# Will this change to a Trainium2 kernel pass its check?

The kernel runs 3 model parts in a row (eva02, sana, gemma270) on the 8 cores of one Trainium2 chip. It is written with Tile and Bass and kept as a source tree under src/, which a build step joins into one file. The check builds it, runs it in the instruction-level simulator with the race detector on, and compares the outputs with a reference. The source before the change passes.

## The change

~~~diff
--- a/src/common/env.py
+++ b/src/common/env.py
@@ -18,7 +18,7 @@
                              late=[("s_b_mup8", 3, 120, lambda: hand_bias(s, self.pid))])
         self.rows = RowBias(tc, arena, "rows", "rows", 0, 2176, [
             ("e_b_gate", 0, 0, e("b_gate")), ("e_b_up", 32, 0, e("b_up")), ("e_b_o", 64, 0, e("b_o")), ("s_b_o", 64, 1024, s("b_o")), ("e_b_down", 96, 0, e("b_down"))])
-        self.pid = None
+        self.pid = self.pid_dve = None
         self.normed, self.kv, self.spread = None, None, {}
         self.sems, self.norms = {}, {n: scratch(arena, n, 4160 + 256 * i) for i, n in enumerate(NORMS)}
     def sem(self, name):
--- a/src/common/exchange.py
+++ b/src/common/exchange.py
@@ -39,6 +39,14 @@
         for rank, route in self._arms():
             if rank:
                 self._send(name, slot(rank), in_, route(rank))
+    def from_last(self, name, out, in_):
+        for rank, route in self._arms():
+            core = route.__defaults__[1]
+            if rank == 7:
+                for r in range(8):
+                    self._send(name, out, in_, route(7 ^ r))
+            inc = bin(get_cc_xor_peer_info(core - rank + 7, 7 ^ rank).peer_dma_mask).count("1")
+            self.cc.wait_inc(self.sem[name], inc, acquire=[out])
     def on_first(self, name, out, announce=True):
         for rank, route in self._arms():
             if rank == 0:
@@ -48,7 +56,7 @@
                     self.cc.wait_inc(self.sem[name], total, acquire=[out])
                 yield core
 def buffers(t):
-    return [t[n][:] for n in ("b0", "b1", "b2", "b3", "own", "h2T_par", "stat_all", "part_in", "hT_s_par", "every", "h16_all", "h2T_s_par", "part_s_in", "x_in", "x2_all", "r_all", "parts")]
+    return [t[n][:] for n in ("b0", "b1", "b2", "b3", "own", "h2T_par", "stat_all", "part_in", "hT_s_par", "every", "rows16", "h2T_s_par", "part_s_in", "x_in", "x2_all", "r_all", "parts")]
 def opened(tc, t, rows):
     return tc.collective(replica_groups=GROUPS, shared_outs=buffers(t) + [r[:, :] for r in rows], sems=len(NAMES))
 
--- a/src/eva02/mixing.py
+++ b/src/eva02/mixing.py
@@ -6,7 +6,8 @@
 class Mixing:
     def __init__(self, env, s, t, pairs):
         self.s, self.t, self.nc, self.ar, self.c, self.pairs = s, t, env.nc, env.arena, env.consts, pairs
-        self.odd = env.nc.vector.partition_id() % 2
+        env.pid_dve = env.nc.vector.partition_id()
+        self.odd = env.pid_dve % 2
         self.at, self.exps, self.p_read, self.rec_read = {}, {}, {}, []
         self.paired = dict.fromkeys((10, 11, 12, 13))
     def dots(self, n, pair=None):
--- a/src/gemma270/hand.py
+++ b/src/gemma270/hand.py
@@ -1,31 +1,45 @@
+import concourse.bass as bass
 from src.common.linear import accumulate
 from src.common.ops import ADD, FN, MULT, SUB, X
 from src.gemma270.config import MASK
 from src.sana.config import EIGHTH, HAND_TILES
-UP, DOWN = 6, 7
+TURN, UP, DOWN = 4, 6, 7
 ROWS = slice(0, EIGHTH // HAND_TILES)
-def collect(env, s, t, ready):
-    for w in ready:
-        s.dve.wait(*w)
-    s.hold(s.dve, s.dve.sig(env.nc.vector.tensor_copy(t["h16"][:], t["h2T_s"][:, :, 112:128])), t["h16"])
-def split_residual(env, s, t):
-    nc, x = env.nc, t["x3"][:, 0:640]
+def own_columns(env, s, t, up):
+    off = env.pid_dve // 2 * EIGHTH
+    for k in range(9):
+        n = up[0][0] + k // 2
+        if k % 2 == 0:
+            s.dve.wait_dma(*env.stream.landed(n))
+        c = s.dve.sig(env.nc.vector.tensor_copy(t["w_up8"][:, k, :], env.stream.peek(n)[:, k % 2, bass.ds(off, EIGHTH)]))
+        if k % 2 or k == 8:
+            s.hold(s.dve, c, env.stream.slot(n))
+    return c
+def turn(env, s, t):
+    nc, ar, v = env.nc, env.arena, env.vec_b
+    for k in range(9):
+        x = nc.tensor.transpose(ar.bank16(TURN)[:, k * 16:k * 16 + 16], t["rows16"][:, k * 128:k * 128 + 128], env.consts.ident[0:16, 0:16])
+    s.dve.wait(s.pe, s.pe.sig(x))
+    g, b = (v.cols[:, v.col[n]:v.col[n] + 9].unsqueeze(2).to_broadcast([128, 9, 16]) for n in ("s_g_m", "s_b_m"))
+    n = s.dve.sig(nc.vector.tensor_tensor(out=t["h16_g"][:], in0=ar.bank16(TURN)[:, 0:144].rearrange("p (k c) -> p k c", k=9), in1=g, op=MULT))
+    s.hold(s.dve, n, ar.pairs[2])
+    s.dve.wait(s.dve, n)
+    s.pe.wait(s.dve, s.dve.sig(nc.vector.tensor_tensor(out=t["h16"][:], in0=t["h16_g"][:], in1=b, op=ADD)))
+    x = t["x3"][:, 0:640]
     n = s.dve.sig(nc.vector.tensor_copy(t["x3h"][:], x))
     s.dve.wait(s.dve, n)
-    return s.dve.sig(nc.vector.tensor_tensor(out=t["x3l"][:], in0=x, in1=t["x3h"][:], op=SUB))
-def up(env, s, t, residual):
+    s.dve.sig(nc.vector.tensor_tensor(out=t["x3l"][:], in0=x, in1=t["x3h"][:], op=SUB))
+def up(env, s, t, ready):
     nc, ar, v = env.nc, env.arena, env.vec_b
-    load, w = env.stream.take(s)
+    s.pe.wait(s.dve, ready)
     for i in range(HAND_TILES):
         cols = slice(i * ROWS.stop, (i + 1) * ROWS.stop)
-        pairs = [(w[:, k, cols], t["h16_all"][:, 7, k * 16:k * 16 + 16]) for k in range(9)]
+        pairs = [(t["w_up8"][:, k, cols], t["h16"][:, k, :]) for k in range(9)]
         x = accumulate(nc, s, ar.bank(UP)[ROWS, i * 16:i * 16 + 16], pairs)
-    p = s.pe.sig(x)
-    env.stream.give(s, load, p)
-    s.act.wait(s.pe, p)
+    s.act.wait(s.pe, s.pe.sig(x))
     for i in range(HAND_TILES):
         a = s.act.sig(nc.scalar.activation(out=t["hid8"][ROWS, i, :], in_=ar.bank(UP)[ROWS, i * 16:i * 16 + 16], func=FN.Gelu_apprx_tanh, bias=v("s_b_mup8", i)[ROWS], scale=1.0))
-    s.pe.wait(s.dve, residual)
+    s.pe.wait(s.dve, s.dve.n)
     for m in range(5):
         for x in ("x3h", "x3l"):
             nc.tensor.matmul(ar.bank(DOWN)[:, m * 16:m * 16 + 16], t[x][:, m * 128:m * 128 + 128], env.consts.last[:], start=m == 0 and x == "x3h", stop=False)
@@ -44,7 +58,7 @@
     n = s.dve.sig(env.nc.vector.tensor_copy(t["part16"][:], src))
     s.hold(s.dve, n, t["part16"])
     s.hold_all([(s.act, hid), (s.dve, n)], ar.pairs[3])
-    s.uses(*(t[x] for x in ("h16_all", "x3h", "x3l", "hid8")))
+    s.uses(*(t[x] for x in ("rows16", "w_up8", "h16_g", "h16", "x3h", "x3l", "hid8")))
     s.reads(env.consts.last)
 def gather_tokens(env, s, t):
     src = t["x_in"][:].rearrange("p r c -> p c r")
@@ -70,5 +84,6 @@
         s.pool.sig(nc.gpsimd.tensor_scalar(out=t["mask"][:, 4 * b:4 * b + 4], in0=col, scalar1=MASK, scalar2=-MASK, op0=MULT, op1=ADD))
     n = s.pool.sig(nc.gpsimd.memset(t["k_new"][:], 0.0))
     s.uses(v.cols, t["turn_c"], t["mask"], t["k_new"], c.last)
+    s.reads(c.last_f)
     return n
 
--- a/src/sana/layer.py
+++ b/src/sana/layer.py
@@ -15,10 +15,9 @@
         return [turner.got[k]]
     p = mlp.up(env, s, t["h2T_s"], loads, (0, 1, 2), range(FIRST_STEPS), before=turn)
     s.hold_all(turner.got[-3:], t["h2T_s"])
-    hand.collect(env, s, t, turner.got[-3:])
     mlp.keep_residual(env, s, t, p)
     env.nc.scalar.preload_act_table_set("gelu_apprx_tanh_and_others")
-    s.uses(*(t[n] for n in ("xh_s", "hT_s", "every", "qT", "bd", "mix_s", "mixT", "rden", "y")))
+    s.uses(*(t[n] for n in ("hT_s", "every", "qT", "bd", "mix_s", "mixT", "rden", "y")))
     s.reads(env.consts.half, env.vec_b.cols, env.rows.tile)
     return loads
 def enter_section(env, t, ex, loads):
@@ -37,13 +36,15 @@
     return loads
 def hand_section(env, t, ex, up):
     with env.lanes.section("s_hand") as s:
-        residual, hid = hand.split_residual(env, s, t), []
+        w, hid = hand.own_columns(env, s, t, up), []
         def between(k):
-            if k == 6:
+            if k == 4:
+                hand.turn(env, s, t)
+            if k == 5:
                 env.stream.lift("h2_s", s, s.pe, s.pe.n)
             if k == 7:
                 up.append(env.stream.take(s))
-                hid.append(hand.up(env, s, t, residual))
+                hid.append(hand.up(env, s, t, w))
         n = mlp.up(env, s, t["h2T_s"], up, (0, 1, 2), range(FIRST_STEPS, 9), after=between)
         hand.down(env, s, t, hid[0])
         own = mlp.gelu(env, s, t, 0, (0, 1, 2), n)
@@ -58,7 +59,7 @@
     with env.lanes.section("s_up") as s:
         down = []
         def between(k):
-            if k == 2:
+            if k == 0:
                 env.stream.lift("tokens", s, s.pe, s.pe.n)
         keys = env.stream.reserve()
         par = mlp.gelu(env, s, t, 1, (3, 4, 5), mlp.up(env, s, t["h2T_s_par"], up, (3, 4, 5), range(9), give=True, after=between))
--- a/src/sana/loads.py
+++ b/src/sana/loads.py
@@ -8,9 +8,8 @@
 def hand_bias(s, pid):
     return s("b_mup")[eighth(pid)].rearrange("(k p) -> k p", k=HAND_TILES)
 def hand_loads(g, env):
-    up = lambda: g("w_mup")[:, eighth(env.pid)].rearrange("(k p) c -> p k c", k=9)
     down = lambda: g("w_mdown")[eighth(env.pid), 0:640].rearrange("(i p) c -> p i c", i=HAND_TILES)
-    return [Load((9, EIGHTH), [(lambda v: v, up)]), Load((HAND_TILES, 640), [(lambda v: v[0:EIGHTH // HAND_TILES], down)])]
+    return [Load((HAND_TILES, 640), [(lambda v: v[0:EIGHTH // HAND_TILES], down)])]
 def loads(g):
     kv = [(lambda v, i=i: v[:, i], by_rows(g(n), 6, 9)) for i, n in enumerate(("w_k", "w_v"))]
     rest = [(lambda v, f=f, pick=pick: f(pick(v)), src) for pick, parts in kv for f, src in parts]
--- a/src/sana/mlp.py
+++ b/src/sana/mlp.py
@@ -28,6 +28,7 @@
 def second_norm(env, s, t, norm):
     nc, ar, xh, v = env.nc, env.arena, t["xh_s"], env.vec_b
     q = [norm.apply(xh[:, cols(n)], ar.bank(5 + n)[:, 0:CHUNK]) for n in range(3)]
+    s.hold(*q[2], xh)
     tiles = [(xh[:, k * 128:k * 128 + 128], q[k // 3], v("s_g_m", k), v("s_b_m", k), t["h2T_s"][:, k, :]) for k in range(9)]
     return Turner(nc, s, ar, env.consts.ident, tiles, [3, 4], lanes=(s.act, s.dve))
 def keep_residual(env, s, t, p):
--- a/src/sana/plan.py
+++ b/src/sana/plan.py
@@ -18,9 +18,11 @@
     "x3h": ([128, 640], BF16, "work", 6400),
     "x3l": ([128, 640], BF16, "work", 7680),
     "hid8": ([128, 3, 16], BF16, "work", 8960),
-    "h16": ([128, 9, 16], BF16, "land", 17664),
-    "part16": ([128, 8, 5, 2], F32, "land", 17952),
-    "h16_all": ([128, 8, 144], BF16, "land", 0),
+    "w_up8": ([128, 9, 360], BF16, "work", 11104),
+    "h16_g": ([128, 9, 16], F32, "work", 9088),
+    "h16": ([128, 9, 16], BF16, "work", 9664),
+    "part16": ([128, 8, 5, 2], F32, "land", 17664),
+    "rows16": ([16, 1152], BF16, "land", 0),
     "x_in": ([128, 8, 10], F32, "land", 2304),
     "every": ([128, 8, 165], BF16, "land", 6336),
     "hT_s_par": ([128, 9, 128], BF16, "land", 8992),
--- a/src/schedule.py
+++ b/src/schedule.py
@@ -47,7 +47,7 @@
         sana_layer.enter_section(env, t, ex, eva02_layer.run(env, t, ex))
         up = sana_layer.attention_section(env, t, ex)
         y0.send(ex)
-        ex.gather("g_in", t["h16_all"][:], t["h16"][:].rearrange("p k c -> p (k c)"))
+        ex.from_last("g_in", t["rows16"][:], t["xh_s"][112:128, :])
         ex.to_partner(("h2_s", t["h2T_s_par"][:], t["h2T_s"][:]))
         sana_layer.hand_section(env, t, ex, up)
         y0.store(ex, 0, 512)
~~~

## Review

The diff replaces the gather into h16_all with from_last, which waits on semaphore g_in in src/common/exchange.py. In that file, how do _arms, _send, gather and the semaphore totals work?

~~~text
$ cat -n src/common/exchange.py | sed -n '1,60p'
1	from concourse import mybir
2	from concourse.replica_groups import get_cc_xor_peer_info
3	from src.common.ops import GROUPS
4	NAMES = ("h0", "h1", "h2", "h3", "mix", "h_mlp", "stats", "part", "h_s", "states", "g_in", "h2_s", "part_s", "tokens", "x2", "r2", "parts", "y0", "y1", "sent")
5	PAIR_INC = 16
6	class Exchange:
7	    def __init__(self, tc, cc):
8	        self.tc, self.cc, self.sem = tc, cc, dict(zip(NAMES, cc.sems))
9	    def gather(self, name, out, in_, pattern="R p f -> S p R f", block=False):
10	        self._broadcast(name, out, in_, block, repeat=pattern)
11	    def gathers(self, *transfers, pattern="R p f -> S p R f"):
12	        for name, out, in_ in transfers:
13	            inc = self.cc.remote_dma_broadcast_einops(out, in_, remote_sem=self.sem[name], local_sem=self.sem["sent"], repeat=pattern)
14	            self.cc.wait_inc(self.sem[name], inc, acquire=[out])
15	        total = len(transfers) * self.tc.nc.gpsimd.remote_dma_broadcast_local_sem_inc
16	        self.cc.wait_inc(self.sem["sent"], total, acquire_for_writing=[x[2] for x in transfers], block_collective=True)
17	    def swap(self, name, out, in_, pattern="R P S F -> S P R F", block=False):
18	        self._broadcast(name, out, in_, block, rearrange=pattern)
19	    def _broadcast(self, name, out, in_, block, **how):
20	        inc = self.cc.remote_dma_broadcast_einops(out, in_, remote_sem=self.sem[name], local_sem=self.sem["sent"], **how)
21	        self.cc.wait_inc(self.sem["sent"], self.tc.nc.gpsimd.remote_dma_broadcast_local_sem_inc, acquire_for_writing=[in_], block_collective=True)
22	        self.cc.wait_inc(self.sem[name], inc, acquire=[out], block_collective=block)
23	    def _arms(self):
24	        for arm in self.tc.SwitchCoreId([mybir.EngineType.Pool]):
25	            core = arm.logical % 128
26	            yield core % 8, lambda x, arm=arm, core=core: get_cc_xor_peer_info(core, x, node_id_4=arm.node_id_4)
27	    def _send(self, name, out, in_, peer, **how):
28	        self.cc.remote_dma(out, in_, remote_sem=self.sem[name], pid=peer.peer_pid, routing_id=peer.peer_routing_id, dma_engine_mask=peer.peer_dma_mask, **how)
29	    def to_partner(self, *transfers):
30	        for _, route in self._arms():
31	            peer = route(1)
32	            for name, out, in_ in transfers:
33	                self._send(name, out, in_, peer, local_sem=self.sem["sent"])
34	            total = len(transfers) * bin(peer.peer_dma_mask).count("1")
35	            self.cc.wait_inc(self.sem["sent"], total, acquire_for_writing=[x[2] for x in transfers], block_collective=True)
36	        for name, out, _ in transfers:
37	            self.cc.wait_inc(self.sem[name], PAIR_INC, acquire=[out])
38	    def to_first(self, name, slot, in_):
39	        for rank, route in self._arms():
40	            if rank:
41	                self._send(name, slot(rank), in_, route(rank))
42	    def on_first(self, name, out, announce=True):
43	        for rank, route in self._arms():
44	            if rank == 0:
45	                core = route.__defaults__[1]
46	                total = sum(bin(get_cc_xor_peer_info(core + r, r).peer_dma_mask).count("1") for r in range(1, 8))
47	                if announce:
48	                    self.cc.wait_inc(self.sem[name], total, acquire=[out])
49	                yield core
50	def buffers(t):
51	    return [t[n][:] for n in ("b0", "b1", "b2", "b3", "own", "h2T_par", "stat_all", "part_in", "hT_s_par", "every", "h16_all", "h2T_s_par", "part_s_in", "x_in", "x2_all", "r_all", "parts")]
52	def opened(tc, t, rows):
53	    return tc.collective(replica_groups=GROUPS, shared_outs=buffers(t) + [r[:, :] for r in rows], sems=len(NAMES))
~~~

The exchange file shows that gather used the sent semaphore to guard its source and to_partner still waits on sent, while from_last passes no local_sem, like to_first. From the schedule hunk: what stands before and after the g_in transfer, and what opens the landing buffers?

~~~text
$ cat -n src/schedule.py | sed -n '1,80p'
1	from concourse import mybir
2	from src.common import exchange
3	from src.common.outputs import Gathered
4	from src.common.rowbias import spread
5	from src.eva02 import layer as eva02_layer
6	from src.eva02 import loads as eva02_loads
7	from src.eva02 import plan as eva02_plan
8	from src.gemma270 import cache
9	from src.gemma270 import layer as gemma_layer
10	from src.gemma270 import loads as gemma_loads
11	from src.gemma270 import plan as gemma_plan
12	from src.sana import layer as sana_layer
13	from src.sana import loads as sana_loads
14	from src.sana import plan as sana_plan
15	def add_loads(env):
16	    e, s, g = (lambda n: env.ins["eva02_" + n]), (lambda n: env.ins["sana_" + n]), (lambda n: env.ins["gemma270_" + n])
17	    eva, sana, st, gemma = eva02_loads.loads(e), sana_loads.loads(s), env.stream, gemma_loads.weights(g)
18	    keys, eighth = [gemma_loads.keys(g, i) for i in range(4)], sana_loads.hand_loads(s, env)
19	    for loads, fence in (
20	        (eva[:1], "start"),
21	        (keys[0] + eva[1:10] + keys[1], "mix"),
22	        (eva[10:12], "h_mlp"),
23	        (eva[12:] + sana[:3], "stats"),
24	        (sana[3:4], "part"),
25	        (sana[4:6] + keys[2], "h_s"),
26	        (sana[6:9], "states"),
27	        (sana[9:14] + eighth, "h2_s"),
28	        (keys[3] + sana[14:15], "tokens"),
29	        (sana[15:] + gemma[:3], "part_s"),
30	    ):
31	        st.add(loads)
32	        st.fence(fence)
33	    st.add(gemma[3:])
34	def run(env, outs):
35	    add_loads(env)
36	    t = env.arena.place_all(eva02_plan.PLAN | sana_plan.PLAN | gemma_plan.plan())
37	    e, n = (lambda x: env.ins["eva02_" + x]), (lambda x: env.ins["sana_" + x])
38	    env.stream.then("start", lambda s: spread(env, s, "b_gu", t["b_gu"], [(t["b_gu"][:, i], e(x)) for i, x in enumerate(("b_gate", "b_up"))]))
39	    env.stream.then("mix", lambda s: (
40	        spread(env, s, "b_kv", t["b_kv"], [(t["b_kv"][:, i], n(x)) for i, x in enumerate(("b_k", "b_v"))]),
41	        spread(env, s, "b_md", t["b_md"], [(t["b_md"][:], n("b_mdown"))])))
42	    env.stream.then("h_mlp", lambda s: cache.load_values(env, s, t, 0))
43	    env.stream.then("stats", lambda s: cache.load_values(env, s, t, 1))
44	    y0, y1 = (Gathered(env, f"y{i}", t[n], w, outs[i]) for i, (n, w) in enumerate((("y", 1024), ("y1", 1152))))
45	    with exchange.opened(env.tc, t, [y0.rows, y1.rows]) as cc, env.tc.manual_schedule(engines={mybir.EngineType.Pool}):
46	        ex = exchange.Exchange(env.tc, cc)
47	        sana_layer.enter_section(env, t, ex, eva02_layer.run(env, t, ex))
48	        up = sana_layer.attention_section(env, t, ex)
49	        y0.send(ex)
50	        ex.gather("g_in", t["h16_all"][:], t["h16"][:].rearrange("p k c -> p (k c)"))
51	        ex.to_partner(("h2_s", t["h2T_s_par"][:], t["h2T_s"][:]))
52	        sana_layer.hand_section(env, t, ex, up)
53	        y0.store(ex, 0, 512)
54	        down, keys = sana_layer.up_section(env, t, ex, up)
55	        ex.to_partner(("part_s", t["part_s_in"][:], t["part_s"][:]))
56	        y0.store(ex, 512, 1024)
57	        sana_layer.down_section(env, t, ex, down)
58	        y1.send(ex)
59	        gemma_layer.attention_section(env, t, keys)
60	        ex.gathers(("x2", t["x2_all"][:], t["x2_g"][:].rearrange("p k b -> p (k b)")), ("r2", t["r_all"][:], t["r2_g"][:]))
61	        y1.store(ex, 0, 512)
62	        gemma_layer.mlp_section(env, t, ex)
63	        y1.store(ex, 512, 1024)
64	        gemma_layer.final_section(env, t, outs[2])
~~~

The schedule shows from_last between y0.send at line 49 and to_partner at 51, and the loads before fence h2_s are sana[9:14] plus eighth, now one load shorter. The changed code uses stream.landed, peek, slot, take and lift: how do slots, load numbers and fences work in src/common/stream.py?

~~~text
$ cat -n src/common/stream.py | sed -n '1,80p'
1	from src.common.arena import BF16, SLOTS, SLOT
2	class Load:
3	    def __init__(self, shape, parts):
4	        self.shape, self.parts = shape, parts
5	class Stream:
6	    def __init__(self, tc, arena):
7	        self.nc, self.arena = tc.nc, arena
8	        self.filled = [tc.alloc_semaphore(f"filled{i}") for i in range(SLOTS)]
9	        self.level = [0] * SLOTS
10	        self.slots = [arena.place(f"slot{i}", [128, SLOT // 2], BF16, "ring", i * SLOT) for i in range(SLOTS)]
11	        self.fences, self.extras = {}, {}
12	        self.loads, self.issued, self.taken, self.credit, self.target = [], 0, 0, {}, {}
13	    def add(self, loads):
14	        self.loads += loads
15	    def fence(self, name):
16	        self.fences[name] = len(self.loads)
17	    def then(self, name, load):
18	        self.extras[name] = load
19	    def lift(self, name, s, lane, count):
20	        del self.fences[name]
21	        self.pump(s, after=(lane, count))
22	        if name in self.extras:
23	            self.extras[name](s)
24	    def slot(self, n):
25	        return self.slots[n % SLOTS]
26	    def view(self, n):
27	        shape = self.loads[n].shape
28	        size = 1
29	        for d in shape:
30	            size *= d
31	        flat = self.slot(n)[:, 0:size]
32	        if len(shape) == 1:
33	            return flat
34	        names = " ".join("abc"[:len(shape)])
35	        return flat.rearrange(f"p ({names}) -> p {names}", **dict(zip("abc", shape)))
36	    def pump(self, s, upto=None, after=None):
37	        if after:
38	            self.nc.sync.wait_ge(after[0].sem, after[1])
39	        while self.issued < min([upto or len(self.loads), len(self.loads), *self.fences.values()]):
40	            n = self.issued
41	            if n >= SLOTS:
42	                if n - SLOTS not in self.credit:
43	                    return
44	                lane, count = self.credit[n - SLOTS]
45	                if lane is not None:
46	                    self.nc.sync.wait_ge(lane.sem, count)
47	            view = self.view(n)
48	            for pick, src in self.loads[n].parts:
49	                self.nc.sync.dma_start(out=pick(view), in_=src() if callable(src) else src).then_inc(self.filled[n % SLOTS], 16)
50	                self.level[n % SLOTS] += 16
51	            self.target[n] = self.level[n % SLOTS]
52	            s.hold(s.pe, max(s.pe.n, 1), self.slot(n))
53	            self.issued += 1
54	    def peek(self, n):
55	        return self.view(n)
56	    def landed(self, n):
57	        return self.filled[n % SLOTS], self.target[n]
58	    def reserve(self):
59	        self.taken += 1
60	        return self.taken - 1
61	    def take(self, s, n=None):
62	        n = self.reserve() if n is None else n
63	        s.pe.wait_dma(self.filled[n % SLOTS], self.target[n])
64	        s.late.append((self.slot(n), lambda: n in self.credit))
65	        return n, self.view(n)
66	    def give(self, s, n, count):
67	        self.credit[n] = (s.pe, count)
68	        s.hold(s.pe, count, self.slot(n))
69	        self.pump(s)
70	    def settle(self):
71	        self.credit = {n: (None, 0) for n in self.credit}
72	def by_rows(src, k0, k1, pick=lambda v: v, cols=None, step=1):
73	    src = src[:, :] if cols is None else src[:, cols]
74	    out = []
75	    for k in range(k0, k1, step):
76	        n = min(step, k1 - k)
77	        part = src[k * 128:(k + n) * 128, :].rearrange("(k p) c -> p k c", k=n)
78	        out.append((lambda v, a=k - k0, b=k - k0 + n: pick(v)[:, a:b], part))
79	    return out
~~~

The diff reads w_mup columns out of staged loads through env.stream.peek with up[0][0] plus k // 2, so what shapes and column ranges do the loads in src/sana/loads.py hold, and in what order?

~~~text
$ cat -n src/sana/loads.py | sed -n '1,40p'
1	import concourse.bass as bass
2	from src.common.stream import Load, by_rows
3	from src.sana.config import EIGHTH, HAND_TILES
4	def three(w, u):
5	    return Load((3, 1152), by_rows(w, 3 * u, 3 * u + 3))
6	def eighth(pid):
7	    return bass.ds(pid // 2 * EIGHTH, EIGHTH)
8	def hand_bias(s, pid):
9	    return s("b_mup")[eighth(pid)].rearrange("(k p) -> k p", k=HAND_TILES)
10	def hand_loads(g, env):
11	    up = lambda: g("w_mup")[:, eighth(env.pid)].rearrange("(k p) c -> p k c", k=9)
12	    down = lambda: g("w_mdown")[eighth(env.pid), 0:640].rearrange("(i p) c -> p i c", i=HAND_TILES)
13	    return [Load((9, EIGHTH), [(lambda v: v, up)]), Load((HAND_TILES, 640), [(lambda v: v[0:EIGHTH // HAND_TILES], down)])]
14	def loads(g):
15	    kv = [(lambda v, i=i: v[:, i], by_rows(g(n), 6, 9)) for i, n in enumerate(("w_k", "w_v"))]
16	    rest = [(lambda v, f=f, pick=pick: f(pick(v)), src) for pick, parts in kv for f, src in parts]
17	    out = [Load((6, 576), by_rows(g("w_k"), 0, 6)), Load((2, 3, 576), rest), Load((6, 576), by_rows(g("w_v"), 0, 6))]
18	    out += [three(g(n), u) for n in ("w_q", "w_o") for u in range(3)]
19	    for k in range(0, 9, 2):
20	        n = min(2, 9 - k)
21	        out.append(Load((n, 1440), by_rows(g("w_mup"), k, k + n)))
22	    out += [three(g("w_mdown"), u) for u in range(3)]
23	    w = g("w_mdown")
24	    out.append(Load((3, 1152), by_rows(w, 9, 11) + [(lambda v: v[96:128, 2], w[1408:1440, :])]))
25	    return out
~~~

Stream lines 41 to 57 show that a load into a slot used before is issued once the slot's earlier load has a credit, that landed(n) needs target[n] set by an issued load, and w_mup is five loads of 1440 columns, sana[9:14]. Open questions: whether all five are issued before own_columns, who lifts fence h2_s and from which PE count. What does src/sana/layer.py do?

~~~text
$ cat -n src/sana/layer.py | sed -n '1,80p'
1	from src.common.ops import ADD
2	from src.gemma270 import cache, hand
3	from src.sana import attend, enter, mlp
4	from src.sana.config import CHUNK, cols
5	FIRST_STEPS = 4
6	def attention(env, s, t):
7	    q = attend.query(env, s, t)
8	    keys = cache.turn_keys(env, s, t, 2, [5, 6, 7, 4], lanes=(s.act, s.dve))
9	    bd = attend.gather_states(env, s, t, keys)
10	    norm = mlp.out_projection(env, s, t, attend.mix(env, s, t, q, bd))
11	    turner, loads = mlp.second_norm(env, s, t, norm), []
12	    def turn(k):
13	        for i in {0: (0, 1), 1: (2,), 2: (3,), 3: (4,)}.get(k, ()):
14	            turner.pair(i)
15	        return [turner.got[k]]
16	    p = mlp.up(env, s, t["h2T_s"], loads, (0, 1, 2), range(FIRST_STEPS), before=turn)
17	    s.hold_all(turner.got[-3:], t["h2T_s"])
18	    hand.collect(env, s, t, turner.got[-3:])
19	    mlp.keep_residual(env, s, t, p)
20	    env.nc.scalar.preload_act_table_set("gelu_apprx_tanh_and_others")
21	    s.uses(*(t[n] for n in ("xh_s", "hT_s", "every", "qT", "bd", "mix_s", "mixT", "rden", "y")))
22	    s.reads(env.consts.half, env.vec_b.cols, env.rows.tile)
23	    return loads
24	def enter_section(env, t, ex, loads):
25	    with env.lanes.section("s_enter") as s:
26	        enter.run(env, s, t, loads)
27	    ex.to_partner(("h_s", t["hT_s_par"][:], t["hT_s"][:]))
28	    env.stream.settle()
29	    with env.lanes.section("s_keys") as s:
30	        enter.partner(env, s, t)
31	    ex.gather("states", t["every"][:], t["state"][:])
32	    env.stream.settle()
33	def attention_section(env, t, ex):
34	    with env.lanes.section("s_attention") as s:
35	        loads = attention(env, s, t)
36	    env.stream.settle()
37	    return loads
38	def hand_section(env, t, ex, up):
39	    with env.lanes.section("s_hand") as s:
40	        residual, hid = hand.split_residual(env, s, t), []
41	        def between(k):
42	            if k == 6:
43	                env.stream.lift("h2_s", s, s.pe, s.pe.n)
44	            if k == 7:
45	                up.append(env.stream.take(s))
46	                hid.append(hand.up(env, s, t, residual))
47	        n = mlp.up(env, s, t["h2T_s"], up, (0, 1, 2), range(FIRST_STEPS, 9), after=between)
48	        hand.down(env, s, t, hid[0])
49	        own = mlp.gelu(env, s, t, 0, (0, 1, 2), n)
50	        s.hold(*own[7], env.arena.pairs[0])
51	        s.hold(*own[11], env.arena.pairs[1], t["hidT_s"])
52	        s.uses(t["h2T_s"], t["x3"])
53	        s.reads(env.vec_b.cols)
54	    ex.swap("tokens", t["x_in"][:], t["part16"][:].rearrange("p s k b -> p s (k b)"), block=True)
55	    env.stream.settle()
56	def up_section(env, t, ex, up):
57	    nc = env.nc
58	    with env.lanes.section("s_up") as s:
59	        down = []
60	        def between(k):
61	            if k == 2:
62	                env.stream.lift("tokens", s, s.pe, s.pe.n)
63	        keys = env.stream.reserve()
64	        par = mlp.gelu(env, s, t, 1, (3, 4, 5), mlp.up(env, s, t["h2T_s_par"], up, (3, 4, 5), range(9), give=True, after=between))
65	        done = mlp.down(env, s, t, 1, down, (6, 7, 0), par, [])
66	        for n in range(3):
67	            lane = (s.dve, s.act, s.dve)[n]
68	            lane.wait(s.pe, done[n])
69	            src = env.arena.bank((6, 7, 0)[n])[:, 0:CHUNK]
70	            v = lane.sig(nc.scalar.copy(t["part_s"][:, cols(n)], src) if lane is s.act else nc.vector.tensor_copy(t["part_s"][:, cols(n)], src))
71	            s.hold(lane, v, t["part_s"], env.arena.pairs[3], env.arena.pairs[0])
72	        nc.scalar.preload_act_table_set("abs_reciprocal_sqrt_and_small")
73	        s.hold(*par[11], env.arena.pairs[1], env.arena.pairs[2], t["hidT_s"])
74	        s.uses(t["h2T_s_par"])
75	        s.reads(env.vec_b.cols)
76	    env.stream.settle()
77	    return down, keys
78	def down_section(env, t, ex, down):
79	    nc = env.nc
80	    with env.lanes.section("s_down") as s:
~~~

The diff adds s.hold(*q[2], xh) in second_norm of src/sana/mlp.py and relies on mlp.up calling after=between with k; does mlp.up wait, take and give in an order that fits between at 4, 5 and 7, and who reads xh_s?

~~~text
$ cat -n src/sana/mlp.py | sed -n '1,80p'
1	from src.common.linear import accumulate
2	from src.common.norm import RowNorm
3	from src.common.ops import ADD, FN
4	from src.common.rowbias import spread_wait
5	from src.common.turn import Turner
6	from src.common.warm import spin
7	from src.sana.config import CHUNK, EPS, HIDDEN_TILES, cols, first, rows
8	def out_projection(env, s, t, turner):
9	    nc, ar = env.nc, env.arena
10	    norm = RowNorm(env, s, "s_m", EPS)
11	    turner.pair(0)
12	    loads = [env.stream.take(s) for _ in range(3)]
13	    pair = lambda k, n: (t["mixT"][:, k, :], loads[k // 3][1][:, k % 3, cols(n)])
14	    for k in range(6):
15	        if k in (1, 2, 3, 4):
16	            turner.pair(k)
17	        s.pe.wait(*turner.got[k])
18	        for n in range(3):
19	            nc.tensor.matmul(ar.bank(5 + n)[:, 0:CHUNK], *pair(k, n), start=False, stop=False)
20	    for n in range(3):
21	        p = s.pe.sig(accumulate(nc, s, ar.bank(5 + n)[:, 0:CHUNK], [pair(k, n) for k in (6, 7, 8)], True, turner.got[6:9]))
22	        norm.chunk(ar.bank(5 + n)[:, 0:CHUNK], (s.pe, p))
23	    for n, _ in loads:
24	        env.stream.give(s, n, p)
25	    norm.finish()
26	    spin(nc, s, ar, 0, env.consts.ident, t["mixT"][:].rearrange("p a b -> p (a b)")[:, 0:512], 7, [])
27	    return norm
28	def second_norm(env, s, t, norm):
29	    nc, ar, xh, v = env.nc, env.arena, t["xh_s"], env.vec_b
30	    q = [norm.apply(xh[:, cols(n)], ar.bank(5 + n)[:, 0:CHUNK]) for n in range(3)]
31	    tiles = [(xh[:, k * 128:k * 128 + 128], q[k // 3], v("s_g_m", k), v("s_b_m", k), t["h2T_s"][:, k, :]) for k in range(9)]
32	    return Turner(nc, s, ar, env.consts.ident, tiles, [3, 4], lanes=(s.act, s.dve))
33	def keep_residual(env, s, t, p):
34	    pairs, out = env.arena.pairs, []
35	    spread_wait(env, s, "b_md")
36	    for n in range(3):
37	        out.append((s.dve, s.dve.sig(env.nc.vector.tensor_tensor(out=t["x3"][:, cols(n)], in0=env.arena.bank(5 + n)[:, 0:CHUNK], in1=t["b_md"][:, cols(n)], op=ADD))))
38	    s.hold(*out[0], pairs[2])
39	    s.hold(*out[2], pairs[3], t["x3"], t["b_md"])
40	    s.hold(s.act, s.act.sig(env.nc.scalar.copy(t["rden"][0:1, 0, 0:1], env.consts.small[0:1, 0:1])), pairs[1])
41	    s.hold(s.pe, p, *pairs[0:2])
42	def up(env, s, src, loads, banks, ks, give=False, before=None, after=None):
43	    nc, ar = env.nc, env.arena
44	    for k in ks:
45	        if k % 2 == 0 and len(loads) < 5:
46	            loads.append(env.stream.take(s))
47	        for w in before(k) if before else ():
48	            s.pe.wait(*w)
49	        w = loads[k // 2][1][:, k % 2]
50	        for m in range(HIDDEN_TILES):
51	            ps = ar.bank(banks[m // 4])[:, m % 4 * 128:m % 4 * 128 + 128]
52	            x = nc.tensor.matmul(ps, w[:, first(m):first(m) + 128], src[:, k, :], start=k == 0 and m % 4 == 0, stop=k == 8 and m % 4 == 3)
53	        n = s.pe.sig(x)
54	        if give and (k % 2 or k == 8):
55	            env.stream.give(s, loads[k // 2][0], n)
56	        if after:
57	            after(k)
58	    return n
59	def gelu(env, s, t, tile, banks, n):
60	    nc, ar, v, got = env.nc, env.arena, env.vec_b, []
61	    s.act.wait(s.pe, n)
62	    for m in range(HIDDEN_TILES):
63	        r = rows(m)
64	        ps = ar.bank(banks[m // 4])[r, m % 4 * 128:m % 4 * 128 + 128]
65	        a = s.act.sig(nc.scalar.activation(out=t["hidT_s"][r, tile, m, :], in_=ps, func=FN.Gelu_apprx_tanh, bias=v("s_b_mup", m)[r], scale=1.0))
66	        got.append((s.act, a))
67	    return got
68	def down(env, s, t, tile, loads, banks, hid, free, order=((0, 1, 2),), after=None, marks=None):
69	    nc, ar, done = env.nc, env.arena, {}
70	    for w in free:
71	        s.pe.wait(*w)
72	    for g, group in enumerate(order):
73	        for k in range(HIDDEN_TILES):
74	            if k % 3 == 0 and len(loads) < 4:
75	                loads.append(env.stream.take(s))
76	            if hid:
77	                s.pe.wait(*hid[k])
78	            r = rows(k)
79	            for n in group:
80	                x = nc.tensor.matmul(ar.bank(banks[n])[:, 0:CHUNK], t["hidT_s"][r, tile, k, :], loads[k // 3][1][r, k % 3, cols(n)], start=k == 0, stop=k == 11)
~~~

The diff moves tiles in src/sana/plan.py, with w_up8 at work 11104, h16_g at 9088, h16 at 9664, part16 at land 17664 and rows16 at land 0. Which other tiles lie at those bytes of the work and land regions in this plan?

~~~text
$ cat -n src/sana/plan.py | sed -n '1,70p'
1	from src.common.ops import BF16, F32
2	PLAN = {
3	    "xh_s": ([128, 1152], BF16, "work", 0),
4	    "state": ([128, 165], BF16, "work", 2304),
5	    "rden": ([128, 3, 12], F32, "work", 2912),
6	    "hT_s": ([128, 9, 128], BF16, "work", 4096),
7	    "kk": ([128, 2, 576], BF16, "work", 6400),
8	    "vv": ([128, 2, 18, 33], BF16, "work", 8704),
9	    "mix_s": ([128, 1152], BF16, "work", 11104),
10	    "mixT": ([128, 9, 128], BF16, "work", 13408),
11	    "bd": ([128, 9, 132], BF16, "work", 15712),
12	    "qT": ([128, 9, 128], BF16, "work", 22144),
13	    "x3": ([128, 1152], F32, "work", 26752),
14	    "hidT_s": ([128, 2, 12, 128], BF16, "work", 31360),
15	    "h2T_s": ([128, 9, 128], BF16, "work", 37888),
16	    "part_s": ([128, 1152], BF16, "work", 11104),
17	    "y1": ([128, 1152], BF16, "work", 22144),
18	    "x3h": ([128, 640], BF16, "work", 6400),
19	    "x3l": ([128, 640], BF16, "work", 7680),
20	    "hid8": ([128, 3, 16], BF16, "work", 8960),
21	    "h16": ([128, 9, 16], BF16, "land", 17664),
22	    "part16": ([128, 8, 5, 2], F32, "land", 17952),
23	    "h16_all": ([128, 8, 144], BF16, "land", 0),
24	    "x_in": ([128, 8, 10], F32, "land", 2304),
25	    "every": ([128, 8, 165], BF16, "land", 6336),
26	    "hT_s_par": ([128, 9, 128], BF16, "land", 8992),
27	    "h2T_s_par": ([128, 9, 128], BF16, "land", 11296),
28	    "part_s_in": ([128, 1152], BF16, "land", 13600),
29	}
~~~

The sana plan shows w_up8 spans work 11104 to 17584 (9 x 360 x 2 bytes), over mix_s, mixT and bd, and layer.py line 21 lists "y" among attention's tiles. Open hazards: shared bytes, the guard of the xh_s source, self-send, DVE slot reads. Which tiles in src/ share those work bytes, and do y and the gemma tiles share them?

~~~text
$ grep -rnE '"(work|land)", |"y"\]|"y", ' src
src/sana/plan.py:3:    "xh_s": ([128, 1152], BF16, "work", 0),
src/sana/plan.py:4:    "state": ([128, 165], BF16, "work", 2304),
src/sana/plan.py:5:    "rden": ([128, 3, 12], F32, "work", 2912),
src/sana/plan.py:6:    "hT_s": ([128, 9, 128], BF16, "work", 4096),
src/sana/plan.py:7:    "kk": ([128, 2, 576], BF16, "work", 6400),
src/sana/plan.py:8:    "vv": ([128, 2, 18, 33], BF16, "work", 8704),
src/sana/plan.py:9:    "mix_s": ([128, 1152], BF16, "work", 11104),
src/sana/plan.py:10:    "mixT": ([128, 9, 128], BF16, "work", 13408),
src/sana/plan.py:11:    "bd": ([128, 9, 132], BF16, "work", 15712),
src/sana/plan.py:12:    "qT": ([128, 9, 128], BF16, "work", 22144),
src/sana/plan.py:13:    "x3": ([128, 1152], F32, "work", 26752),
src/sana/plan.py:14:    "hidT_s": ([128, 2, 12, 128], BF16, "work", 31360),
src/sana/plan.py:15:    "h2T_s": ([128, 9, 128], BF16, "work", 37888),
src/sana/plan.py:16:    "part_s": ([128, 1152], BF16, "work", 11104),
src/sana/plan.py:17:    "y1": ([128, 1152], BF16, "work", 22144),
src/sana/plan.py:18:    "x3h": ([128, 640], BF16, "work", 6400),
src/sana/plan.py:19:    "x3l": ([128, 640], BF16, "work", 7680),
src/sana/plan.py:20:    "hid8": ([128, 3, 16], BF16, "work", 8960),
src/sana/plan.py:21:    "h16": ([128, 9, 16], BF16, "land", 17664),
src/sana/plan.py:22:    "part16": ([128, 8, 5, 2], F32, "land", 17952),
src/sana/plan.py:23:    "h16_all": ([128, 8, 144], BF16, "land", 0),
src/sana/plan.py:24:    "x_in": ([128, 8, 10], F32, "land", 2304),
src/sana/plan.py:25:    "every": ([128, 8, 165], BF16, "land", 6336),
src/sana/plan.py:26:    "hT_s_par": ([128, 9, 128], BF16, "land", 8992),
src/sana/plan.py:27:    "h2T_s_par": ([128, 9, 128], BF16, "land", 11296),
src/sana/plan.py:28:    "part_s_in": ([128, 1152], BF16, "land", 13600),
src/sana/enter.py:11:    nc, ar, x, xh, v = env.nc, env.arena, t["y"], t["xh_s"], env.vec_b
src/sana/attend.py:33:    nc.tensor.matmul(ar.bank(5 + n)[:, 0:CHUNK], c.ident, t["y"][:, cols(n)], start=False, stop=False)
src/schedule.py:44:    y0, y1 = (Gathered(env, f"y{i}", t[n], w, outs[i]) for i, (n, w) in enumerate((("y", 1024), ("y1", 1152))))
src/gemma270/plan.py:16:           "x2_all": ([128, 8, 10], F32, "land", 16064), "parts": ([128, 8, 80], BF16, "land", 16384), "r_all": ([128, 8, 2], F32, "land", 19712)}
src/gemma270/plan.py:24:        out[name] = (shape, dt, "work", at)
src/eva02/plan.py:3:    "trig": ([128, 2, 1024], BF16, "work", 0),
src/eva02/plan.py:4:    "expand": ([128, 2, 8, 64], BF16, "work", 4096),
src/eva02/plan.py:5:    "angles": ([128, 2, 8, 32], BF16, "work", 8192),
src/eva02/plan.py:6:    "raw": ([128, 3, 1024], BF16, "work", 9216),
src/eva02/plan.py:7:    "x4": ([128, 4, 1024], BF16, "work", 15360),
src/eva02/plan.py:8:    "xh": ([128, 2, 1024], BF16, "work", 9216),
src/eva02/plan.py:9:    "w_gain": ([128, 3, 8, 128], BF16, "work", 23552),
src/eva02/plan.py:10:    "turn": ([128, 2, 2, 512], BF16, "work", 15360),
src/eva02/plan.py:11:    "probs": ([128, 6, 2, 512], BF16, "work", 23552),
(61 lines in all)
~~~

The grep stopped at its line limit and did not place y, and gemma's work tiles are placed by a loop near line 24 of src/gemma270/plan.py. Which work offsets do gemma's tiles take, and can any early-prepared tile (k_new, mask, turn_c of the hand.py hunk) meet bytes 9088 to 9952 or 11104 to 17584?

~~~text
$ cat -n src/gemma270/plan.py | sed -n '1,40p'
1	from src.common.ops import BF16, F32
2	SMALL = [
3	    ("turn_c", [128, 2, 5, 2], F32), ("mask", [128, 8], BF16), ("k_new", [128, 2, 128], BF16), ("x_tok", [128, 5, 2], BF16), ("sq", [128, 80], BF16), ("r_x", [128, 2], F32), ("e_x", [128, 2], F32), ("r_d", [128, 2], F32), ("r_v", [128, 1], F32),
4	    ("h", [128, 5, 2], BF16), ("tmp", [128, 10], F32), ("sq_qk", [128, 20], BF16), ("r_qk", [128, 10], F32),
5	    ("qk_n", [128, 5, 2, 2], F32), ("qk_u", [128, 5, 2, 2], F32), ("qk_w", [128, 5, 2, 2], F32), ("q_T", [128, 4, 2, 2], BF16),
6	    ("v_new", [128, 256], BF16), ("m_part", [128, 8], BF16),
7	    ("m_one", [128, 1], BF16), ("s_sub", [128, 144], F32),
8	    ("p_T", [128, 2, 18, 4], BF16), ("sums", [128, 8], F32), ("mix_g", [128, 4, 2, 2], BF16), ("r_o", [128, 2], F32),
9	    ("x2_g", [128, 5, 2], F32), ("sq2", [128, 10], BF16), ("r2_g", [128, 2], F32), ("r_m", [128, 16], F32),
10	    ("h_n", [128, 80], F32), ("h2_g", [128, 5, 16], BF16), ("ge", [128, 2, 16], F32), ("hid_g", [128, 2, 16], BF16),
11	    ("part", [128, 80], BF16), ("y_sum", [128, 5, 16], F32), ("out_T", [128, 5, 16], BF16),
12	    ("out_g", [128, 640], BF16),
13	]
14	def plan():
15	    out = {f"KT{b}": ([128, 2, 2176], BF16, "cache", 17408 + 8704 * b) for b in range(2)} | {"V": ([128, 2, 17, 256], BF16, "cache", 0),
16	           "x2_all": ([128, 8, 10], F32, "land", 16064), "parts": ([128, 8, 80], BF16, "land", 16384), "r_all": ([128, 8, 2], F32, "land", 19712)}
17	    at = 40192
18	    for name, shape, dt in SMALL:
19	        size = 4 if dt == F32 else 2
20	        for n in shape[1:]:
21	            size *= n
22	        if at + size > 46272:
23	            at = 0
24	        out[name] = (shape, dt, "work", at)
25	        at += -(-size // 32) * 32
26	    return out
~~~

The gemma plan starts at work 40192, and its tiles through out_g total 5824 bytes below the 46272 limit, so they miss the new tiles. Open: lane hold and release rules, SLOTS, norm.apply's engine, self-send. Where are hold, uses, reads, late, SLOTS, apply and partition_id set in src/?

~~~text
$ grep -rnE 'late\b|^SLOTS?\b.*=|def (hold|hold_all|uses|reads|apply|wait|wait_dma|sig|section)\b|partition_id|\.pid\b|"y": |last_f' src
src/sana/mlp.py:1:from src.common.linear import accumulate
src/sana/mlp.py:21:        p = s.pe.sig(accumulate(nc, s, ar.bank(5 + n)[:, 0:CHUNK], [pair(k, n) for k in (6, 7, 8)], True, turner.got[6:9]))
src/sana/loads.py:11:    up = lambda: g("w_mup")[:, eighth(env.pid)].rearrange("(k p) c -> p k c", k=9)
src/sana/loads.py:12:    down = lambda: g("w_mdown")[eighth(env.pid), 0:640].rearrange("(i p) c -> p i c", i=HAND_TILES)
src/sana/attend.py:1:from src.common.linear import accumulate
src/sana/attend.py:11:        w = accumulate(nc, s, ps, [(loads[k // 3][1][:, k % 3, m * 128:m * 128 + 128], t["hT_s"][:, k, :]) for k in range(TILES)])
src/common/rowbias.py:19:    def wait(self, s):
src/common/norm.py:34:    def apply(self, out, src):
src/common/arena.py:3:SLOT, SLOTS = 7168, 14
src/common/stream.py:64:        s.late.append((self.slot(n), lambda: n in self.credit))
src/common/lanes.py:5:    def sig(self, inst):
src/common/lanes.py:9:    def wait(self, other, n):
src/common/lanes.py:13:    def wait_dma(self, sem, n):
src/common/lanes.py:20:        self.done, self.all, self.read, self.late, self.norm_read = {}, [], [], [], {}
src/common/lanes.py:21:    def hold(self, lane, n, *tensors):
src/common/lanes.py:23:    def hold_all(self, waits, *tensors):
src/common/lanes.py:26:    def uses(self, *tensors):
src/common/lanes.py:28:    def reads(self, *tensors):
src/common/lanes.py:32:        for tensor, given in self.late:
src/common/lanes.py:46:    def section(self, name):
src/common/consts.py:23:        self.last_f = arena.place("last_f", [128, 16], F32, "consts", 6208)
src/common/consts.py:31:        queue.dma_start(out=self.last_f[:], in_=src.rearrange("o p c -> (o p) c")).then_inc(landed, 16)
src/common/consts.py:41:        s.reads(self.first, self.last_f)
src/common/vectors.py:3:    def __init__(self, tc, arena, name, at, entries, overlap=False, late=()):
src/common/vectors.py:4:        self.nc, self.arena, self.entries, self.overlap, self.late, self.col, n = tc.nc, arena, entries, overlap, late, {}, 0
src/common/vectors.py:8:        for key, rows, _, _ in late:
src/common/vectors.py:30:        for key, rows, width, src in self.late:
src/common/env.py:18:                             late=[("s_b_mup8", 3, 120, lambda: hand_bias(s, self.pid))])
src/common/env.py:21:        self.pid = None
src/common/linear.py:1:def accumulate(nc, s, out, pairs, opened=False, ready=(), before=None):
src/gemma270/hand.py:1:from src.common.linear import accumulate
src/gemma270/hand.py:22:        x = accumulate(nc, s, ar.bank(UP)[ROWS, i * 16:i * 16 + 16], pairs)
src/gemma270/hand.py:56:    s.pool.sig(nc.gpsimd.tensor_copy(c.last[:], c.last_f[:]))
src/gemma270/mlp.py:1:from src.common.linear import accumulate
src/gemma270/mlp.py:25:            v = accumulate(nc, s, ar.bank(3 + i)[:, m * 16:m * 16 + 16], pairs)
src/gemma270/mlp.py:46:        v = accumulate(nc, s, ar.bank(5)[:, m * 16:m * 16 + 16], [(w[:, k, m * 128:m * 128 + 128], t["hid_g"][:, k, :]) for k in range(2)])
src/gemma270/mlp.py:55:    p = s.pe.sig(accumulate(nc, s, ar.bank(7)[:, 0:80], [(env.consts.ident, t["parts"][:, r, :] if r else t["part"][:]) for r in range(8)]))
src/gemma270/project.py:1:from src.common.linear import accumulate
src/gemma270/project.py:27:        v = accumulate(nc, s, ar.bank(1)[:, 2 * m:2 * m + 2], [(w[k], h[:, k, :]) for k in range(5)])
src/gemma270/project.py:61:    s.act.wait(s.pe, s.pe.sig(accumulate(nc, s, sums, [(env.consts.ones, sq[:, :, j]) for j in range(2)])))
(54 lines in all)
~~~

The grep gave SLOTS = 14 at arena.py:3, so the loads sana[9:14] take distinct slots, and placed hold, uses and late in src/common/lanes.py. Norm.apply's engine is not shown yet. How do hold, reads and late release a tile, and do they cover the DVE copies from the stream slots and xh_s's writers?

~~~text
$ cat -n src/common/lanes.py | sed -n '1,80p'
1	from contextlib import contextmanager
2	class Lane:
3	    def __init__(self, eng, sem):
4	        self.eng, self.sem, self.n, self.seen = eng, sem, 0, {}
5	    def sig(self, inst):
6	        inst.then_inc(self.sem, 1)
7	        self.n += 1
8	        return self.n
9	    def wait(self, other, n):
10	        if n > self.seen.get(id(other), 0):
11	            self.seen[id(other)] = n
12	            self.eng.wait_ge(other.sem, n)
13	    def wait_dma(self, sem, n):
14	        self.eng.wait_ge(sem, n)
15	class Section:
16	    def __init__(self, nc, sems):
17	        self.pe, self.act, self.dve, self.pool = (
18	            Lane(e, s) for e, s in zip((nc.tensor, nc.scalar, nc.vector, nc.gpsimd), sems)
19	        )
20	        self.done, self.all, self.read, self.late, self.norm_read = {}, [], [], [], {}
21	    def hold(self, lane, n, *tensors):
22	        self.done.setdefault((lane.sem, n), []).extend(t[:] for t in tensors)
23	    def hold_all(self, waits, *tensors):
24	        for w in waits:
25	            self.hold(*w, *tensors)
26	    def uses(self, *tensors):
27	        self.all.extend(tensors)
28	    def reads(self, *tensors):
29	        self.read.extend(tensors)
30	    def close(self):
31	        first = max(self.pe.n - 1, 1)
32	        for tensor, given in self.late:
33	            if not given():
34	                self.hold(self.pe, first, tensor)
35	        self.hold(self.dve, 1, *self.read)
36	        lanes = [x for x in (self.pe, self.act, self.dve, self.pool) if x.n]
37	        for x in lanes:
38	            self.hold(x, x.n, *self.all)
39	        return self.done
40	class Lanes:
41	    def __init__(self, tc):
42	        self.tc = tc
43	        self.sets = [[tc.alloc_semaphore(f"{e}{i}") for e in ("pe", "act", "dve", "pool")] for i in range(2)]
44	        self.turn = 0
45	    @contextmanager
46	    def section(self, name):
47	        s = Section(self.tc.nc, self.sets[self.turn])
48	        self.turn ^= 1
49	        done = {}
50	        with self.tc.tile_critical(name=name, done=done):
51	            yield s
52	            done.update(s.close())
~~~

Section.close in lanes.py shows that uses holds a tile on the last count of each lane with signals, while hold names one lane and count. With xh_s out of uses, its guard for the g_in source is q[2] alone. Norm.apply at line 34 of norm.py decides it: do the three chunks run on one engine, in order?

~~~text
$ cat -n src/common/norm.py | sed -n '8,60p'
8	        self.nc, self.s, self.m, self.eps, self.n = env.tc.nc, s, env.norms[site], env.consts.eps[eps], 0
9	        s.uses(*(self.m[n] for n in ("st", "mv", "rs")))
10	        s.reads(env.consts.small)
11	    def chunk(self, src, *ready):
12	        i, self.n = self.n, self.n + 1
13	        for w in ready:
14	            self.s.dve.wait(*w)
15	        if i == 0 and self.s.norm_read.get(self.site):
16	            self.s.dve.wait(*self.s.norm_read[self.site])
17	        self.last = self.s.dve.sig(self.nc.vector.bn_stats(out=self.m["st"][:, 6 * i:6 * i + 6], in_=src))
18	        return self.last
19	    def finish(self):
20	        nc, s, m = self.nc, self.s, self.m
21	        s.dve.wait(s.dve, self.last)
22	        a = s.dve.sig(nc.vector.bn_aggr(out=m["mv"][:], in_=m["st"][:, 0:6 * self.n]))
23	        s.act.wait(s.dve, a)
24	        self.ready = s.act.sig(nc.scalar.activation(out=m["rs"][:], in_=m["mv"][:, 1:2], func=FN.Abs_reciprocal_sqrt, bias=self.eps, scale=1.0))
25	    def shift(self):
26	        s, m = self.s, self.m
27	        s.uses(m["mr"])
28	        s.dve.wait(s.act, self.ready)
29	        n = s.dve.sig(self.nc.vector.scalar_tensor_tensor(out=m["mr"][:], in0=m["mv"][:, 0:1], scalar=-1.0, in1=m["rs"][:], op0=MULT, op1=MULT))
30	        s.act.wait(s.dve, n)
31	    def apply_act(self, out, src):
32	        s, m = self.s, self.m
33	        return s.act, s.act.sig(self.nc.scalar.activation(out=out, in_=src, func=FN.Identity, scale=m["rs"][:, 0:1], bias=m["mr"][:, 0:1]))
34	    def apply(self, out, src):
35	        s, m = self.s, self.m
36	        s.dve.wait(s.act, self.ready)
37	        s.norm_read[self.site] = (s.act, self.ready)
38	        return s.dve, s.dve.sig(self.nc.vector.tensor_scalar(out=out, in0=src, scalar1=m["mv"][:, 0:1], scalar2=m["rs"][:, 0:1], op0=SUB, op1=MULT))
~~~

Norm.py lines 34 to 38 answer the question: the three writes of xh_s are all signalled on DVE in order, so q[2] covers them. Still open are the self-send from rank 7, the lifetime of the DVE partition id and the order of the reads of last_f. Does the changed kernel pass the check?

## Verdict

1. The change sends core 7's 16 rows of xh_s with from_last, turns them in s_hand, and copies the w_mup eighth from staged loads instead of loading it.
2. Source: gather waited on sent; from_last does not. Norm.apply writes xh_s on DVE in order (norm.py 34-38), so q[2] covers the writes. Of the later tiles read, the gemma tiles start at work 40192, so no overwrite was found there; the full work list was cut off.
3. w_up8 spans 11104 + 9*360*2 = 17584, over mix_s, mixT and bd, which attention holds to its last counts (uses, close). h16_g and h16 end at 9952. part16 ends at 17664 + 320 = 17984; rows16 ends at land 2304, where x_in starts.
4. Slots: SLOTS is 14, and the five w_mup loads precede the hand load under the same fence, so their targets are likely set. DVE waits on landed; PE waits for the copies before the later gives that allow reuse (stream.py 43-46).
5. Numbering: up.append takes the fifth w_mup load, then hand.down likely takes the remaining hand load. Offsets pid // 2 * 360 stay within 1440.
6. Bank 4 lies outside up's banks 0 to 2 and banks 6 and 7; pairs[2] is held until DVE has read it.
7. The heaviest risk is from_last: each rank counts the mask of core 7's route to it. Route 0, the self-send, was not read in the library and stays open, as do the DVE register's lifetime and the order of the last_f reads. These are weighed as likely sound.

Forecast: passes.

## The check

~~~text
tile_stack_eva02_sana_gemma270.py: 48 modules, 2265 lines
Relative error of output 0 in the simulator: 4.933e-03
Relative error of output 1 in the simulator: 4.371e-03
Relative error of output 2 in the simulator: 5.964e-03
1 passed
~~~

## What the pass rests on

The check passed with relative errors of 4.933e-03, 4.371e-03 and 5.964e-03, without showing why. The DVE copies into w_up8 read five stream slots that DMA fills, and stream.py line 49 signals arrival on filled. Does the safety rest on the DVE wait for landed(n) in own_columns?

The wait s.dve.wait_dma(*env.stream.landed(n)) in own_columns orders the DMA writes of the five w_mup loads before the DVE copies that read their slots into w_up8. The PE waits in stream.take order those writes for PE; the lines read show none that passes this order on to DVE before own_columns for the later loads. Without the wait, DVE reads a slot while nothing orders the read after its DMA write, so the simulator's race detector should report RaceCondition: a data race, even if the bytes have landed in time.

~~~diff
--- a/src/gemma270/hand.py
+++ b/src/gemma270/hand.py
@@ -9,8 +9,6 @@
     off = env.pid_dve // 2 * EIGHTH
     for k in range(9):
         n = up[0][0] + k // 2
-        if k % 2 == 0:
-            s.dve.wait_dma(*env.stream.landed(n))
         c = s.dve.sig(env.nc.vector.tensor_copy(t["w_up8"][:, k, :], env.stream.peek(n)[:, k % 2, bass.ds(off, EIGHTH)]))
         if k % 2 or k == 8:
             s.hold(s.dve, c, env.stream.slot(n))
~~~

The build should succeed and the run should stop with a data race: RaceCondition between a DMA write of a stream slot holding w_mup and the DVE tensor_copy that reads it into w_up8.

~~~text
tile_stack_eva02_sana_gemma270.py: 48 modules, 2263 lines
E   concourse.bass_interp.WorkerRaceCondition: Worker process crashed during simulation: 1 (exit code 1), 2 (exit code 1), 3 (exit code 1), 4 (exit code 1), 5 (exit code 1), 6 (exit code 1), 7 (exit code 1), 8 (exit code 1)
E   Worker 1 raised bass_rust.RaceCondition: Single-core race (core 0)
E   READ(timed_kernel/slot0_94) without proper synchronization with prior op WRITE(timed_kernel/slot0_94) that updates filled0 to 112, but this READ only waited on filled0 >= 96. The prior op is SDMA packets on HWDGE queue of SP (qSPDynamicHW) engines 0,1,2,3,4,5,6,7,8,9,10,11,12,13,14,15 (#133 on engine 0).
E   Prior Instruction I-8824 :  SP DMACopy out=[dt.bfloat16@timed_kernel/slot0_94_set:[[3584, 128], [1, 1440]]] in=[dt.bfloat16@sana_w_mup_set+737280:[[1440, 128], [1, 1440]]] queue=qSPDynamicHW mode=Copy oob_is_err=True cce_op=AluOpType.bypass single_packet=False ant_dge_precooked=True  update:S[filled0]+=16 layer=timed_kernel
E   Current Instruction I-11632 : DVE TensorCopy out=[dt.bfloat16@timed_kernel/w_up8_211_set+1440:[[3240, 128], [1, 360]]] in=[dt.bfloat16@timed_kernel/slot0_94_set:R[DVE_tmp_30876][[3584, 128], [1, 360]]]  update:S[dve0]++1 layer=timed_kernel
E   Prior WRITE AP: PhysicalAccessPattern(ap=[[3584, 128], [1, 1440]], offset=0, dtype=dt.bfloat16, dynamic_ap_info=None, memref='timed_kernel/slot0_94', memsetref='timed_kernel/slot0_94_set', shape_register=None, bass_ap=None)
E   Current READ AP: PhysicalAccessPattern(ap=[[3584, 128], [1, 360]], offset=0, dtype=dt.bfloat16, dynamic_ap_info=None, memref='timed_kernel/slot0_94', memsetref='timed_kernel/slot0_94_set', shape_register=None, bass_ap=None)
E   Shadow view of prior WRITE:1488
E   Shadow view of current READ:1707
E   Prior Instruction Traceback:
E     File "test_sim_stack_eva02_sana_gemma270.py", line 1161, in test_tile_stack_eva02_sana_gemma270
E       _rtest()
E     File "test_sim_stack_eva02_sana_gemma270.py", line 867, in test_tile_stack_eva02_sana_gemma270
E       _ret = tile_stack_eva02_sana_gemma270_kernel(tc, ins, outs)
E     File "src/main.py:17, in tile_stack_eva02_sana_gemma270_kernel
E       schedule__run(common_env__Env(tc, common_arena__Arena(tc.nc, ctx), ins), outs)
E     File "src/schedule.py:48, in schedule__run
E       up = sana_layer__attention_section(env, t, ex)
E     File "src/sana/layer.py:34, in sana_layer__attention_section
E       loads = sana_layer__attention(env, s, t)
E     File "src/sana/layer.py:7, in sana_layer__attention
E       q = sana_attend__query(env, s, t)
E     File "src/sana/attend.py:16, in sana_attend__query
E       env.stream.lift("states", s, s.pe, p)
E     File "src/common/stream.py:21, in lift
E       self.pump(s, after=(lane, count))
E     File "src/common/stream.py:49, in pump
E       self.nc.sync.dma_start(out=pick(view), in_=src() if callable(src) else src).then_inc(self.filled[n % common_arena__SLOTS], 16)
E   Current Instruction Traceback:
E     File "test_sim_stack_eva02_sana_gemma270.py", line 1161, in test_tile_stack_eva02_sana_gemma270
E       _rtest()
E     File "test_sim_stack_eva02_sana_gemma270.py", line 867, in test_tile_stack_eva02_sana_gemma270
E       _ret = tile_stack_eva02_sana_gemma270_kernel(tc, ins, outs)
E     File "src/main.py:17, in tile_stack_eva02_sana_gemma270_kernel
E       schedule__run(common_env__Env(tc, common_arena__Arena(tc.nc, ctx), ins), outs)
E     File "src/schedule.py:52, in schedule__run
E       sana_layer__hand_section(env, t, ex, up)
E     File "src/sana/layer.py:39, in sana_layer__hand_section
E       w, hid = gemma270_hand__own_columns(env, s, t, up), []
E     File "src/gemma270/hand.py:12, in gemma270_hand__own_columns
E       c = s.dve.sig(env.nc.vector.tensor_copy(t["w_up8"][:, k, :], env.stream.peek(n)[:, k % 2, gemma270_hand__bass.ds(off, sana_config__EIGHTH)]))
E   caused by RuntimeError: in instruction I-11632: OpDebugInfo(OpDebugInfoData { op_name: None, tensorizer_id: None, filename: Some("tile_stack_eva02_sana_gemma270.py"), lineno: Some(1422), bass_funcname: Some("gemma270_hand__own_columns"), kernel_name: Some("test_tile_stack_eva02_sana_gemma270:timed_kernel"), 
E   (The other workers' errors are in this exception's `raised`, and on stderr.)
1 failed
~~~

## Why

In src/gemma270/hand.py, own_columns makes DVE read the stream slots that hold w_mup. DMA writes them and signals filled (stream.py line 49), and DVE waits for each load's target through landed(n). Without that wait the run failed with RaceCondition: worker 1's DVE copy of k = 4 into w_up8 (offset 1440 = 4 x 360) read slot0 having waited for filled0 >= 96, while the write raised it to 112. The copies for k = 0 to 3 were not named there; PE had taken their two loads in s_attention. The runs do not isolate the other parts of the change, such as from_last with its self-send and the hold on xh_s.

In these runs the reads of the w_mup slots held with each load's arrival on filled awaited before them, and failed once DVE's own wait was removed.

Read before the verdict: src/common/exchange.py:1-60, src/schedule.py:1-80, src/common/stream.py:1-80, src/sana/loads.py:1-40, src/sana/layer.py:1-80, src/sana/mlp.py:1-80, src/sana/plan.py:1-70, src/gemma270/plan.py:1-40, src/common/lanes.py:1-80, src/common/norm.py:8-60.
